# Will this change to a Trainium2 kernel pass its check?

The kernel runs 3 model parts in a row (gte, moonl, ernie) on the 8 cores of one Trainium2 chip. It is written with Tile and Bass and kept as a source tree under src/, which a build step joins into one file. The check builds it, runs it in the instruction-level simulator with the race detector on, and compares the outputs with a reference. The source before the change passes.

## The change

~~~diff
--- a/src/common/sems.py
+++ b/src/common/sems.py
@@ -6,10 +6,10 @@
     "sm", "rd", "dg", "st", "p", "pv", "ls", "nm",
     "nz", "ns", "nc", "nq", "ng", "nl", "nr", "nt", "no",
     "mtd", "op", "gt", "up", "ga", "hd", "dn", "pt", "su",
-    "ro", "mt8", "mtp", "mtc", "lt", "la", "lx", "lz", "ltt", "rk", "rq", "qx", "lp", "kn", "ke", "qo_d", "qo_a", "ko", "rx", "y1", "y3",
+    "ro", "mt8", "mtp", "mtc", "lt", "la", "lx", "lz", "ltt", "rk", "rq", "qx", "lp", "kn", "ke", "qo_d", "qo_a", "ko", "rx", "y1", "fp", "fs",
     "kp", "kev_a", "kev_d", "eq", "er", "erp", "es", "em", "emp", "ew", "ev", "en", "eo", "er2", "er3", "ex", "eg", "eh", "ed", "ef", "ey",
     "rwp", "rw",
-    "hi", "xa", "xx1", "xp1_1", "xp1_2", "xp1_3", "l0", "xk", "xl", "xn", "xr", "xm", "xx2", "xp2_1", "xp2_2", "xp2_3", "l1", "xy", "xo", "xh", "x2A", "xf", "sent",
+    "hi", "xa", "xx1", "xp1_1", "xp1_2", "xp1_3", "l0", "xk", "xl", "xn", "xr", "xm", "xx2", "xp2_1", "xp2_2", "xp2_3", "l1", "xe", "xy", "xo", "xh", "x2A", "xf", "sent",
     "s_mix", "s_x1", "s_part", "s_lat", "s_mmix", "s_h2", "s_mpart", "s_y",
     "done0", "done1", "done2",
 )
--- a/src/ernie/plan.py
+++ b/src/ernie/plan.py
@@ -10,7 +10,7 @@
 MLP = stack(W2, W3, ("ewo", (P, 8, 1024), BF), ("ewu", (P, 8, 384), BF))
 PARTNER = stack(moonl.BASE, moonl.ACT["x2"][0], ("x6", (P, 2, 8, 3), BF), ("xoR", (P, 8, 3), F32))
 ACTS = stack(
-    moonl.ACT["x2"][0], moonl.ACT["mact"][0],
+    KEYS["ewg"][0] + 6 * KB, W1,
     ("esq", (P, 2, 8, 3), BF), ("exg", (P, 2, 8, 3), F32), ("ers", (P, 6), F32), ("eh6", (P, 2, 8, 3), BF), ("qk", (P, 10, 6), F32), ("et", (P, 9, 6), F32), ("eq6", (P, 9, 6), BF),
     ("m1", (P, 48), F32), ("m2", (P, 48), F32), ("m3", (48, 1), F32), ("dg", (48, 48), BF), ("pT", (P, 11, 48), BF), ("pn", (P, 48), F32), ("pvn", (P, 48), F32), ("tot", (P, 48), F32),
     ("emix", (P, 48), BF), ("xoS", (P, 8, 3), F32), ("ex2", (P, 8, 3), F32), ("esq2", (P, 8, 3), BF), ("exg2", (P, 8, 3), F32), ("ers2", (P, 3), F32), ("eh2", (P, 8, 3), BF), ("h2A", (P, 8, 24), BF),
--- a/src/ernie/qkv.py
+++ b/src/ernie/qkv.py
@@ -5,7 +5,7 @@
 from src.common.stream import landed
 def act(k):
     act, e, s = k.nc.scalar, k.e, k.s
-    act.wait_ge(s.y3, 1)
+    act.wait_ge(s.fs, 4)
     act.wait_ge(s.xy, GOT)
     act.activation(e.esq[:], e.x6[:], ACT.Square).then_inc(s.nq, 1)
     act.wait_ge(s.ns, 7)
@@ -29,7 +29,7 @@
     pe.matmul(k.bank.f32(2, 54), k.c.swap_f[:], e.qk[:, 0:9].rearrange("p j n -> p (j n)"), start=True, stop=True).then_inc(s.erp, 1)
 def dve(k):
     dve, e, s = k.nc.vector, k.e, k.s
-    dve.wait_ge(s.y3, 1)
+    dve.wait_ge(s.fs, 4)
     dve.wait_ge(s.xy, GOT)
     dve.tensor_tensor(e.exg[:], e.x6[:], spread(cast(col(k, "ernie_g_a"), 3), 1, 2), op=ALU.mult).then_inc(s.ng, 1)
     dve.wait_ge(s.ng, 5)
--- /dev/null
+++ b/src/moonl/first.py
@@ -0,0 +1,36 @@
+from src.common import exchange
+from src.common.exchange import GOT
+from src.common.isa import ALU
+from src.moonl.config import CFG
+def out(k):
+    return k.bank.f32(0, 96).rearrange("p (m s n) -> p s m n", m=8, s=4)
+def pe(k):
+    pe, m, s = k.nc.tensor, k.m, k.s
+    pe.wait_ge(s.hd, 10)
+    for t in range(8):
+        for f, (_, n) in enumerate(CFG.TILES):
+            hid = m.mhid[:n, f].rearrange("p (s n) -> p s n", s=4)[:, :, 0:3]
+            last = pe.matmul(k.bank.f32(0, 96)[:, 12 * t : 12 * t + 12].rearrange("p (s n) -> p s n", s=4), m.mwd[:n, f, t * 128 : (t + 1) * 128], hid,
+                             start=f == 0, stop=f == len(CFG.TILES) - 1)
+    last.then_inc(s.fp, 1)
+def act(k):
+    act, m, s = k.nc.scalar, k.m, k.s
+    act.wait_ge(s.fp, 1)
+    act.copy(m.fpart[:], out(k)[:, 1:4]).then_inc(s.fp, 1)
+def dve(k):
+    dve, m, s = k.nc.vector, k.m, k.s
+    dve.wait_ge(s.fp, 2)
+    dve.tensor_tensor(m.fsum[:], out(k)[:, 0], m.x2[:, :, 0:3], op=ALU.add).then_inc(s.fs, 1)
+    dve.wait_ge(s.xe, 3 * GOT)
+    for j in range(3):
+        dve.wait_ge(s.fs, j + 1)
+        dve.tensor_tensor(k.e.x6[:, 0] if j == 2 else m.fsum[:], m.fsum[:], m.frecv[:, j], op=ALU.add).then_inc(s.fs, 1)
+def pool(k):
+    pool, m, s = k.nc.gpsimd, k.m, k.s
+    pool.wait_ge(s.fp, 2)
+    for x in range(1, 4):
+        exchange.to_die(k, m.frecv[:, x - 1], m.fpart[:, x - 1], x, s.xe, s.sent)
+def pool_on(k):
+    k.nc.gpsimd.wait_ge(k.s.fs, 4)
+    exchange.to_partner(k, k.e.x6[:, 1], k.e.x6[:, 0], k.s.xy, k.s.s_y)
+
--- a/src/moonl/mlp.py
+++ b/src/moonl/mlp.py
@@ -2,6 +2,7 @@
 from src.common.exchange import GOT
 from src.common.isa import ALU
 from src.common.stream import landed
+from src.moonl import first
 from src.moonl.config import CFG
 def pe(k):
     pe, m, s = k.nc.tensor, k.m, k.s
@@ -11,6 +12,7 @@
     pe.wait_ge(s.xx2, 3 * GOT)
     for g in range(4):
         mlp.up_pe(k, CFG, m.h2[:], m.mwg, m.mwu, g, 6)
+    first.pe(k)
     for slot in (1, 2, 3, 0):
         mlp.down_pe(k, CFG, m.mhid, m.mwd, slot, 6)
 def act(k):
@@ -19,22 +21,24 @@
     for g in range(4):
         mlp.up_act(k, CFG, m.mact, g, 6)
     act.preload_act_table_set(norms.TABLES)
+    first.act(k)
     mlp.parts_act(k, CFG, m.mpart, 4, 3)
 def dve(k):
     dve, m, s = k.nc.vector, k.m, k.s
-    x6 = k.e.x6
     for g in range(4):
         mlp.up_dve(k, CFG, m.mact, m.mhid, g, 6)
+    first.dve(k)
+def finish_dve(k):
+    dve, m, s = k.nc.vector, k.m, k.s
     mlp.sum_dve(k, m.x2[:].rearrange("p t n -> p (t n)"), m.mrecv, m.mu[:], (s.xp2_1, s.xp2_2, s.xp2_3), 3)
     dve.wait_ge(s.dn, 8)
-    first = lambda ap: ap.rearrange("p (t n) -> p t n", t=8)[:, :, 0:3]
-    dve.tensor_tensor(x6[:, 0], first(k.bank.f32(4, 512)), first(m.mu[:]), op=ALU.add).then_inc(s.y3, 1)
     dve.tensor_tensor(m.y1T[:].rearrange("p t n -> p (t n)"), k.bank.f32(4, 512), m.mu[:], op=ALU.add).then_inc(s.y1, 1)
 def pool(k):
     s = k.s
+    first.pool(k)
     for x, arrived in ((1, s.xp2_1), (2, s.xp2_2), (3, s.xp2_3)):
         k.nc.gpsimd.wait_ge(s.pt, 3 + x)
         exchange.to_die(k, k.m.mrecv[:, x - 1], k.m.mpart[:, x - 1], x, arrived, s.s_mpart)
-    k.nc.gpsimd.wait_ge(k.s.y3, 1)
-    exchange.to_partner(k, k.e.x6[:, 1], k.e.x6[:, 0], k.s.xy, k.s.s_y)
+        if x == 1:
+            first.pool_on(k)
 
--- a/src/moonl/plan.py
+++ b/src/moonl/plan.py
@@ -15,10 +15,10 @@
 ACT = stack(
     BASE, ACTS_END,
     ("mixR", (64, 8, 128), BF), ("x2", (P, 8, 64), F32), ("xg2", (P, 8, 64), F32), ("rs2", (P, 64), F32), ("h2", (P, 4, 8, 64), BF),
-    ("mact", (P, 2, 512), F32), ("mhid", (P, 6, 256), BF), ("mpart", (P, 3, 512), BF), ("mrecv", (P, 3, 512), BF), ("y1T", (P, 8, 64), BF),
+    ("mact", (P, 2, 512), F32), ("mhid", (P, 6, 256), BF), ("mpart", (P, 3, 512), BF), ("mrecv", (P, 3, 512), BF), ("fpart", (P, 3, 8, 3), F32), ("frecv", (P, 3, 8, 3), F32), ("fsum", (P, 8, 3), F32), ("y1T", (P, 8, 64), BF),
 )
 LATE = {**stack(ACT["xg2"][0], ACT["rs2"][0], ("mu", (P, 512), F32)), **stack(ACT["mact"][0], ACT["mhid"][0], ("mrows", (64, 1024), BF)),
-        **stack(ACT["mpart"][0], ACT["mrecv"][0], ("sq2", (P, 8, 64), BF)), **stack(ACT["mrecv"][0], ACT["y1T"][0], ("mixT", (P, 8, 64), BF))}
+        **stack(ACT["mpart"][0], ACT["mrecv"][0], ("sq2", (P, 8, 64), BF)), **stack(ACT["mrecv"][0], ACT["fpart"][0], ("mixT", (P, 8, 64), BF))}
 ACT_END = ACT["y1T"][0] + 1024
 PLAN = {**KEEP, **MLP, **OUT, **IN, **ATT, **ACT, **LATE}
 
--- a/src/schedule.py
+++ b/src/schedule.py
@@ -76,7 +76,7 @@
     m_rows.pool(k)
     e_oproj.pool(k)
     e_mlp.pool(k)
-    for sem, sends in ((s.s_mpart, 3), (s.s_y, 1), (s.sent, 7)):
+    for sem, sends in ((s.s_mpart, 3), (s.s_y, 1), (s.sent, 10)):
         nc.gpsimd.wait_ge(sem, sends * SENT)
 def pe(k):
     k.pid_pe = k.nc.tensor.partition_id()
@@ -141,6 +141,7 @@
     m_oproj.dve(k)
     m_mlp.dve(k)
     e_qkv.dve(k)
+    m_mlp.finish_dve(k)
     e_attn.dve(k)
     m_rows.dve(k)
     e_oproj.dve(k)
~~~

## Review

The diff moves a partial result for three columns through a new file, first.py. The question here is what order src/schedule.py gives to the tensor, scalar and vector engines around the changed functions.

~~~text
$ cat -n src/schedule.py | sed -n '80,155p'
80	        nc.gpsimd.wait_ge(sem, sends * SENT)
81	def pe(k):
82	    k.pid_pe = k.nc.tensor.partition_id()
83	    k.nc.tensor.wait_ge(k.s.ones, 1)
84	    warm.keep(k, 6, 7)
85	    g_turn.pe(k)
86	    g_qkv.pe(k)
87	    g_attn.pe(k, k.ga)
88	    g_turn.pe_own(k)
89	    params.pe(k)
90	    g_oproj.pe(k)
91	    g_mlp.pe(k)
92	    m_inp.pe(k)
93	    m_proj.pe(k)
94	    g_rows.pe(k)
95	    e_keys.pe(k)
96	    m_lift.pe(k)
97	    m_attn.pe(k, k.ma)
98	    m_oproj.pe(k)
99	    m_mlp.pe(k)
100	    e_qkv.pe(k)
101	    e_attn.pe(k)
102	    m_rows.pe(k)
103	    e_oproj.pe(k)
104	    e_mlp.pe(k)
105	    e_mlp.finish_pe(k)
106	def act(k):
107	    consts.act_loads(k)
108	    k.nc.scalar.preload_act_table_set("natural_log_exp_and_others")
109	    g_turn.act(k)
110	    g_qkv.act(k)
111	    attention.act(k, k.ga)
112	    g_turn.act_own(k)
113	    g_oproj.act(k)
114	    g_mlp.act(k)
115	    m_inp.act(k)
116	    m_proj.act(k)
117	    e_keys.act(k)
118	    m_lift.act(k)
119	    attention.act(k, k.ma)
120	    m_oproj.act(k)
121	    m_mlp.act(k)
122	    e_qkv.act(k)
123	    e_attn.act(k)
124	    e_oproj.act(k)
125	    e_mlp.act(k)
126	    e_mlp.finish_act(k)
127	def dve(k):
128	    k.pid_dve = k.nc.vector.partition_id()
129	    g_turn.dve(k)
130	    g_qkv.dve(k)
131	    attention.dve(k, k.ga)
132	    params.dve(k)
133	    g_oproj.dve(k)
134	    g_mlp.dve(k)
135	    m_inp.dve(k)
136	    m_proj.dve(k)
137	    g_rows.dve(k)
138	    e_keys.dve(k)
139	    m_lift.dve(k)
140	    attention.dve(k, k.ma)
141	    m_oproj.dve(k)
142	    m_mlp.dve(k)
143	    e_qkv.dve(k)
144	    e_attn.dve(k)
145	    m_rows.dve(k)
146	    e_oproj.dve(k)
147	    e_mlp.dve(k)
148	    e_mlp.finish_dve(k)
149	def run(tc, ins, outs):
150	    nc = tc.nc
151	    k = SimpleNamespace(tc=tc, nc=nc, ins=ins, outs=outs, s=sems.make(tc), bank=arena.Banks(nc), tables=consts.tables(nc))
152	    k.c, k.g, k.m, k.e = (arena.place(nc, p) for p in (consts.PLAN, g_plan.PLAN, m_plan.PLAN, e_plan.PLAN))
153	    s = k.s
154	    k.ga, k.ma = g_attn.describe(k), m_attn.describe(k)
155	    placed = [t[:] for part in (k.c, k.g, k.m, k.e) for t in vars(part).values()] + [k.bank.all[:]]
~~~

src/schedule.py lines 99 to 105, 121 to 126 and 142 to 148 give the order: m_mlp, then e_qkv, then later stages; finish_dve would follow e_qkv.dve. What does src/moonl/mlp.py do before the change?

~~~text
$ cat -n src/moonl/mlp.py | sed -n '1,50p'
1	from src.common import exchange, mlp, norms
2	from src.common.exchange import GOT
3	from src.common.isa import ALU
4	from src.common.stream import landed
5	from src.moonl.config import CFG
6	def pe(k):
7	    pe, m, s = k.nc.tensor, k.m, k.s
8	    for name in ("mwg", "mwu", "mwd"):
9	        landed(k, pe, name)
10	    pe.wait_ge(s.no, 5)
11	    pe.wait_ge(s.xx2, 3 * GOT)
12	    for g in range(4):
13	        mlp.up_pe(k, CFG, m.h2[:], m.mwg, m.mwu, g, 6)
14	    for slot in (1, 2, 3, 0):
15	        mlp.down_pe(k, CFG, m.mhid, m.mwd, slot, 6)
16	def act(k):
17	    act, m, s = k.nc.scalar, k.m, k.s
18	    act.preload_act_table(CFG.FUNC)
19	    for g in range(4):
20	        mlp.up_act(k, CFG, m.mact, g, 6)
21	    act.preload_act_table_set(norms.TABLES)
22	    mlp.parts_act(k, CFG, m.mpart, 4, 3)
23	def dve(k):
24	    dve, m, s = k.nc.vector, k.m, k.s
25	    x6 = k.e.x6
26	    for g in range(4):
27	        mlp.up_dve(k, CFG, m.mact, m.mhid, g, 6)
28	    mlp.sum_dve(k, m.x2[:].rearrange("p t n -> p (t n)"), m.mrecv, m.mu[:], (s.xp2_1, s.xp2_2, s.xp2_3), 3)
29	    dve.wait_ge(s.dn, 8)
30	    first = lambda ap: ap.rearrange("p (t n) -> p t n", t=8)[:, :, 0:3]
31	    dve.tensor_tensor(x6[:, 0], first(k.bank.f32(4, 512)), first(m.mu[:]), op=ALU.add).then_inc(s.y3, 1)
32	    dve.tensor_tensor(m.y1T[:].rearrange("p t n -> p (t n)"), k.bank.f32(4, 512), m.mu[:], op=ALU.add).then_inc(s.y1, 1)
33	def pool(k):
34	    s = k.s
35	    for x, arrived in ((1, s.xp2_1), (2, s.xp2_2), (3, s.xp2_3)):
36	        k.nc.gpsimd.wait_ge(s.pt, 3 + x)
37	        exchange.to_die(k, k.m.mrecv[:, x - 1], k.m.mpart[:, x - 1], x, arrived, s.s_mpart)
38	    k.nc.gpsimd.wait_ge(k.s.y3, 1)
39	    exchange.to_partner(k, k.e.x6[:, 1], k.e.x6[:, 0], k.s.xy, k.s.s_y)
~~~

The schedule puts the moonl MLP on the tensor, scalar and vector engines ahead of e_qkv. The question here is which banks, semaphores and counts the shared helpers in src/common/mlp.py use for up, down, parts and sum.

~~~text
$ cat -n src/common/mlp.py | sed -n '1,80p'
1	from src.common.isa import ALU
2	SLOTS = 4
3	def bank(k, cfg, b, g, j):
4	    n = SLOTS * cfg.TOK
5	    return k.bank.f32(b, n, rows=(0, cfg.TILES[cfg.GROUPS[g][0]][1]), at=j * n)
6	def whole(k, cfg, b, g):
7	    return k.bank.f32(b, len(cfg.GROUPS[g]) * SLOTS * cfg.TOK, rows=(0, cfg.TILES[cfg.GROUPS[g][0]][1]))
8	def up_pe(k, cfg, xp, wg, wu, g, g0):
9	    pe, s = k.nc.tensor, k.s
10	    if g >= 2:
11	        pe.wait_ge(s.hd, g0 + g - 1)
12	    for w, b, sem in ((wg, g % 2, s.gt), (wu, 2 + g % 2, s.up)):
13	        for j, f in enumerate(cfg.GROUPS[g]):
14	            first, n = cfg.TILES[f]
15	            out = bank(k, cfg, b, g, j).rearrange("p (s n) -> p s n", s=SLOTS)
16	            for t in range(cfg.KT):
17	                last = pe.matmul(out, w[:, t, first : first + n], xp[:, :, t, :], start=t == 0, stop=t == cfg.KT - 1)
18	        last.then_inc(sem, 1)
19	def up_act(k, cfg, buf, g, g0):
20	    act, s = k.nc.scalar, k.s
21	    src = whole(k, cfg, g % 2, g)
22	    act.wait_ge(s.gt, g0 + g + 1)
23	    if g >= 2:
24	        act.wait_ge(s.hd, g0 + g - 1)
25	    act.activation(buf[: src.shape[0], g % 2, : src.shape[1]], src, cfg.FUNC).then_inc(s.ga, 1)
26	def up_dve(k, cfg, buf, hid, g, g0):
27	    dve, s = k.nc.vector, k.s
28	    src, tiles = whole(k, cfg, 2 + g % 2, g), cfg.GROUPS[g]
29	    dve.wait_ge(s.up, g0 + g + 1)
30	    dve.wait_ge(s.ga, g0 + g + 1)
31	    out = hid[: src.shape[0], tiles[0] : tiles[-1] + 1, :].rearrange("p m n -> p (m n)")
32	    dve.tensor_tensor(out, buf[: src.shape[0], g % 2, : src.shape[1]], src, op=ALU.mult).then_inc(s.hd, 1)
33	def down_pe(k, cfg, hid, wd, slot, g0):
34	    pe, s = k.nc.tensor, k.s
35	    ps = k.bank.f32(4 + slot, cfg.KT * cfg.TOK)
36	    for g, tiles in enumerate(cfg.GROUPS):
37	        if slot == 1:
38	            pe.wait_ge(s.hd, g0 + g + 1)
39	        for f in tiles:
40	            n = cfg.TILES[f][1]
41	            for m in range(cfg.KT):
42	                last = pe.matmul(ps[:, m * cfg.TOK : (m + 1) * cfg.TOK], wd[:n, f, m * 128 : (m + 1) * 128], hid[:n, f, slot * cfg.TOK : (slot + 1) * cfg.TOK],
43	                                 start=f == 0 and m == 0, stop=f == len(cfg.TILES) - 1 and m == cfg.KT - 1)
44	    last.then_inc(s.dn, 1)
45	def parts_act(k, cfg, part, d0, p0):
46	    act, s = k.nc.scalar, k.s
47	    for x in range(1, SLOTS):
48	        act.wait_ge(s.dn, d0 + x)
49	        act.copy(part[:, x - 1], k.bank.f32(4 + x, cfg.KT * cfg.TOK)).then_inc(s.pt, 1)
50	def sum_dve(k, x, recv, u, arrived, u0):
51	    dve, s = k.nc.vector, k.s
52	    for j in range(SLOTS - 1):
53	        dve.wait_ge(arrived[j], 16)
54	        if j:
55	            dve.wait_ge(s.su, u0 + j)
56	        dve.tensor_tensor(u, u if j else x, recv[:, j], op=ALU.add).then_inc(s.su, 1)
57	    dve.wait_ge(s.su, u0 + SLOTS - 1)
~~~

The diff adds fpart, frecv and fsum ahead of y1T in moonl. The question here is which bounds and neighbours src/moonl/plan.py gives these tiles.

~~~text
$ cat -n src/moonl/plan.py | sed -n '1,40p'
1	from src.common.arena import ACTS, ACTS_END, END, KB, LAND, LAND_END, W1, W2, W3, stack
2	from src.common.isa import BF, F32, P
3	KEEP = stack(LAND + 16 * KB, LAND_END, ("land1", (64, 8, 1024), BF), ("latA", (P, 8, 2, 64), BF), ("krA", (96, 8, 64), BF), ("qA", (96, 8, 128), BF))
4	MLP = {**stack(W1, W2, ("mwd", (P, 6, 1024), BF)), **stack(W2, W3, ("mwg", (P, 8, 704), BF), ("mwu", (P, 8, 704), BF))}
5	OUT = stack(W3 + 34 * KB, END, ("mwo", (P, 8, 1024), BF))
6	IN = stack(W3, W3 + 34 * KB, ("wq9", (P, 9, 12, 128), BF), ("wkv", (P, 8, 288), BF), ("lift", (P, 2, 2, 128), BF), ("tab", (64, 2, 16), BF), ("tab8", (64, 2, 8, 16), BF))
7	BASE = ACTS + 1920 + 960 + 1536
8	ATT = stack(
9	    BASE, ACTS_END,
10	    ("msq", (P, 6, 64), BF), ("mxg", (P, 8, 64), F32), ("mrs", (P, 64), F32), ("h", (P, 8, 64), BF), ("csT", (P, 2, 64), BF), ("qn", (P, 8, 64), BF), ("qr", (P, 2, 2, 64), BF),
11	    ("mt", (P, 4, 2, 64), F32), ("kt", (64, 4, 16), F32), ("ss", (64, 1), F32), ("junk", (64, 256), BF), ("lat", (64, 256), BF), ("kr", (64, 32), BF), ("latT", (P, 2, 64), BF),
12	    ("krT", (96, 64), BF), ("latP", (P, 2, 512), BF), ("mq", (P, 2, 512), BF), ("mk", (P, 2, 512), BF), ("mv", (P, 4, 2, 65), BF), ("mpT", (P, 2, 4, 512), BF),
13	    ("mdiag", (P, 8, 128), BF), ("mmx", (P, 8), F32), ("mrc", (P, 2, 4), F32), ("mix", (P, 4, 128), BF),
14	)
15	ACT = stack(
16	    BASE, ACTS_END,
17	    ("mixR", (64, 8, 128), BF), ("x2", (P, 8, 64), F32), ("xg2", (P, 8, 64), F32), ("rs2", (P, 64), F32), ("h2", (P, 4, 8, 64), BF),
18	    ("mact", (P, 2, 512), F32), ("mhid", (P, 6, 256), BF), ("mpart", (P, 3, 512), BF), ("mrecv", (P, 3, 512), BF), ("y1T", (P, 8, 64), BF),
19	)
20	LATE = {**stack(ACT["xg2"][0], ACT["rs2"][0], ("mu", (P, 512), F32)), **stack(ACT["mact"][0], ACT["mhid"][0], ("mrows", (64, 1024), BF)),
21	        **stack(ACT["mpart"][0], ACT["mrecv"][0], ("sq2", (P, 8, 64), BF)), **stack(ACT["mrecv"][0], ACT["y1T"][0], ("mixT", (P, 8, 64), BF))}
22	ACT_END = ACT["y1T"][0] + 1024
23	PLAN = {**KEEP, **MLP, **OUT, **IN, **ATT, **ACT, **LATE}
~~~

The diff moves the start and end of the ernie ACTS stack. The question here is which tiles src/ernie/plan.py places around that range.

~~~text
$ cat -n src/ernie/plan.py | sed -n '1,50p'
1	from src.common.arena import END, KB, W0, W1, W2, W3, stack
2	from src.common.isa import BF, F32, P
3	from src.moonl import plan as moonl
4	LATER = moonl.KEEP["latA"][0]
5	KEEP = {**stack(LATER, LATER + 2 * KB, ("h2R", (24, 1024), BF)), **stack(LATER + 2 * KB, LATER + 5 * KB, ("parts", (P, 8, 192), BF)), **stack(LATER + 5 * KB, LATER + 6 * KB, ("x2A", (P, 8, 24), F32))}
6	KEYS = stack(W0, W1, ("kc", (P, 6, 11, 128), BF), ("ewg", (P, 8, 384), BF))
7	CACHE = stack(W3, W3 + 34 * KB, ("kT", (P, 66, 128), BF), ("vc", (P, 6, 11, 128), BF))
8	PROJ = stack(W3 + 34 * KB, END, ("ewq", (P, 8, 1024), BF))
9	SMALL = stack(W2 + 22 * KB + 512, W3, ("ewk", (P, 8, 128), BF), ("ewv", (P, 8, 128), BF), ("ewd", (P, 3, 1024), BF))
10	MLP = stack(W2, W3, ("ewo", (P, 8, 1024), BF), ("ewu", (P, 8, 384), BF))
11	PARTNER = stack(moonl.BASE, moonl.ACT["x2"][0], ("x6", (P, 2, 8, 3), BF), ("xoR", (P, 8, 3), F32))
12	ACTS = stack(
13	    moonl.ACT["x2"][0], moonl.ACT["mact"][0],
14	    ("esq", (P, 2, 8, 3), BF), ("exg", (P, 2, 8, 3), F32), ("ers", (P, 6), F32), ("eh6", (P, 2, 8, 3), BF), ("qk", (P, 10, 6), F32), ("et", (P, 9, 6), F32), ("eq6", (P, 9, 6), BF),
15	    ("m1", (P, 48), F32), ("m2", (P, 48), F32), ("m3", (48, 1), F32), ("dg", (48, 48), BF), ("pT", (P, 11, 48), BF), ("pn", (P, 48), F32), ("pvn", (P, 48), F32), ("tot", (P, 48), F32),
16	    ("emix", (P, 48), BF), ("xoS", (P, 8, 3), F32), ("ex2", (P, 8, 3), F32), ("esq2", (P, 8, 3), BF), ("exg2", (P, 8, 3), F32), ("ers2", (P, 3), F32), ("eh2", (P, 8, 3), BF), ("h2A", (P, 8, 24), BF),
17	    ("eact", (P, 72), F32), ("ehid", (P, 3, 24), BF), ("epart", (P, 192), BF), ("yT", (P, 8, 24), BF),
18	)
19	ROWS = {**stack(moonl.ACT["mhid"][0], moonl.ACT["mpart"][0], ("erows", (24, 1024), BF)), **stack(moonl.ACT["mact"][0] + 2 * KB, moonl.ACT["mhid"][0], ("hrow", (3, 1024), BF))}
20	PLAN = {**KEEP, **KEYS, **CACHE, **PROJ, **SMALL, **MLP, **PARTNER, **ACTS, **ROWS}
~~~

The diff changes the waits that open act and dve in e_qkv. The question here is which tiles and banks src/ernie/qkv.py writes while finish_dve is now still pending.

~~~text
$ cat -n src/ernie/qkv.py | sed -n '1,80p'
1	from src.common.consts import col
2	from src.common.exchange import GOT
3	from src.common.isa import ACT, ALU, cast, spread
4	from src.common.norms import act_rstd
5	from src.common.stream import landed
6	def act(k):
7	    act, e, s = k.nc.scalar, k.e, k.s
8	    act.wait_ge(s.y3, 1)
9	    act.wait_ge(s.xy, GOT)
10	    act.activation(e.esq[:], e.x6[:], ACT.Square).then_inc(s.nq, 1)
11	    act.wait_ge(s.ns, 7)
12	    act_rstd(k, k.bank.f32(0, 6), 1024, k.c.eps[:, 1:2], 4, e.ers[:])
13	def pe(k):
14	    pe, e, s = k.nc.tensor, k.e, k.s
15	    pe.wait_ge(s.nq, 5)
16	    for t in range(8):
17	        last = pe.matmul(k.bank.f32(0, 6).rearrange("p (s n) -> p s n", s=2), k.c.ones[:], e.esq[:, :, t, :], start=t == 0, stop=t == 7)
18	    last.then_inc(s.ns, 1)
19	    for name in ("ewk", "ewv", "ewq"):
20	        landed(k, pe, name)
21	    pe.wait_ge(s.no, 6)
22	    ps = k.bank.f32(1, 60).rearrange("p (j s n) -> p j s n", j=10, s=2)
23	    for j in range(10):
24	        w, first = ((e.ewq, 128 * j), (e.ewk, 0), (e.ewv, 0))[max(0, j - 7)]
25	        for t in range(8):
26	            last = pe.matmul(ps[:, j], w[:, t, first : first + 128], e.eh6[:, :, t, :], start=t == 0, stop=t == 7)
27	    last.then_inc(s.eq, 1)
28	    pe.wait_ge(s.er, 1)
29	    pe.matmul(k.bank.f32(2, 54), k.c.swap_f[:], e.qk[:, 0:9].rearrange("p j n -> p (j n)"), start=True, stop=True).then_inc(s.erp, 1)
30	def dve(k):
31	    dve, e, s = k.nc.vector, k.e, k.s
32	    dve.wait_ge(s.y3, 1)
33	    dve.wait_ge(s.xy, GOT)
34	    dve.tensor_tensor(e.exg[:], e.x6[:], spread(cast(col(k, "ernie_g_a"), 3), 1, 2), op=ALU.mult).then_inc(s.ng, 1)
35	    dve.wait_ge(s.ng, 5)
36	    dve.wait_ge(s.nr, 5)
37	    dve.tensor_tensor(e.eh6[:], e.exg[:], spread(e.ers[:].rearrange("p (s n) -> p s n", s=2), 2, 8), op=ALU.mult).then_inc(s.no, 1)
38	    dve.wait_ge(s.eq, 1)
39	    dve.tensor_copy(e.qk[:].rearrange("p j n -> p (j n)"), k.bank.f32(1, 60)).then_inc(s.er, 1)
40	    dve.wait_ge(s.er, 1)
41	    dve.tensor_scalar(e.et[:], e.qk[:, 0:9], k.c.ecs[:, 0:1], None, op0=ALU.mult).then_inc(s.er, 1)
42	    dve.wait_ge(s.er, 2)
43	    dve.wait_ge(s.erp, 1)
44	    dve.scalar_tensor_tensor(e.eq6[:].rearrange("p j n -> p (j n)"), k.bank.f32(2, 54), k.c.ecs[:, 1:2], e.et[:].rearrange("p j n -> p (j n)"), op0=ALU.mult, op1=ALU.add).then_inc(s.er, 1)
~~~

finish_dve reads bank 4, mu, x2 and mrecv after e_qkv.dve. Hazards named: bank 4 reuse, the moved ACTS bytes below W1, and capacity. Which banks and waits does src/ernie/attn.py have?

~~~text
$ cat -n src/ernie/attn.py | sed -n '1,80p'
1	from src.common.isa import ACT, ALU, AX, spread
2	from src.common.stream import landed
3	from src.ernie.config import COLS, NK, SCALE, SEQ, SPLIT
4	PARTS = ((3, 0, SPLIT), (4, SPLIT, NK - SPLIT))
5	def bank(k, part):
6	    b, _, n = PARTS[part]
7	    return k.bank.f32(b, COLS * n).rearrange("p (t c) -> p t c", c=COLS)
8	def pe(k):
9	    pe, e, s = k.nc.tensor, k.e, k.s
10	    pe.wait_ge(s.er, 3)
11	    pe.wait_ge(s.kev_d, 9)
12	    pe.wait_ge(s.kev_a, 8)
13	    new = k.bank.f32(5, COLS)
14	    for j in range(SEQ):
15	        q = e.eq6[:, 0:8, j]
16	        pe.matmul(new[:, 8 * j : 8 * j + 8], e.eq6[:, 8, j : j + 1].to_broadcast([128, 128]), q, start=j == 0, stop=j == SEQ - 1)
17	    for part, (_, first, n) in enumerate(PARTS):
18	        for t in range(n):
19	            for j in range(SEQ):
20	                last = pe.matmul(bank(k, part)[:, t, 8 * j : 8 * j + 8], e.kT[:, 11 * j + first + t, :], e.eq6[:, 0:8, j], start=t == 0 and j == 0, stop=t == n - 1 and j == SEQ - 1)
21	        last.then_inc(s.es, 1)
22	    pe.wait_ge(s.em, 4)
23	    pe.transpose(k.bank.f32(6, 128, rows=(0, COLS)), e.m1[:], k.c.id_f[:]).then_inc(s.emp, 1)
24	    pe.wait_ge(s.em, 6)
25	    for part, (_, _, n) in enumerate(PARTS):
26	        pe.matmul(bank(k, part), k.c.ones[:COLS, :], spread(e.dg[:], 1, n), start=False, stop=True, skip_group_check=True).then_inc(s.emp, 1)
27	    pe.matmul(new, k.c.ones[:COLS, :], e.dg[:], start=False, stop=True, skip_group_check=True).then_inc(s.emp, 1)
28	    landed(k, pe, "vc")
29	    pe.wait_ge(s.ew, 2)
30	    for t in range(NK):
31	        last = pe.matmul(k.bank.f32(0, COLS), k.c.ones[:], e.pT[:, t, :], start=t == 0, stop=t == NK - 1)
32	    last.then_inc(s.ev, 1)
33	    for j in range(SEQ):
34	        for t in range(NK):
35	            last = pe.matmul(k.bank.f32(1, COLS)[:, 8 * j : 8 * j + 8], e.vc[:, j, t, :], e.pT[:, t, 8 * j : 8 * j + 8], start=t == 0, stop=t == NK - 1)
36	    last.then_inc(s.ev, 1)
37	def act(k):
38	    act, e, s = k.nc.scalar, k.e, k.s
39	    for part, (_, first, n) in enumerate(PARTS):
40	        act.wait_ge(s.emp, 2 + part)
41	        act.activation(e.pT[:, first : first + n, :], bank(k, part), ACT.Exp, scale=SCALE).then_inc(s.ew, 1)
42	    act.wait_ge(s.emp, 4)
43	    act.activation(e.pn[:], k.bank.f32(5, COLS), ACT.Exp, scale=SCALE).then_inc(s.ew, 1)
44	def dve(k):
45	    dve, e, s = k.nc.vector, k.e, k.s
46	    for part, dst in enumerate((e.m1, e.m2)):
47	        dve.wait_ge(s.es, part + 1)
48	        dve.tensor_reduce(dst[:], bank(k, part).rearrange("p t c -> p c t"), axis=AX.X, op=ALU.max).then_inc(s.em, 1)
49	    dve.wait_ge(s.em, 1)
50	    dve.tensor_tensor(e.m1[:], e.m1[:], k.bank.f32(5, COLS), op=ALU.max).then_inc(s.em, 1)
51	    dve.wait_ge(s.em, 3)
52	    dve.tensor_tensor(e.m1[:], e.m1[:], e.m2[:], op=ALU.max).then_inc(s.em, 1)
53	    dve.wait_ge(s.emp, 1)
54	    dve.tensor_reduce(e.m3[:], k.bank.f32(6, 128, rows=(0, COLS)), axis=AX.X, op=ALU.max).then_inc(s.em, 1)
55	    dve.wait_ge(s.em, 5)
56	    dve.tensor_scalar(e.dg[:], k.c.id[:COLS, :COLS], e.m3[:], -1.0, op0=ALU.mult, op1=ALU.mult).then_inc(s.em, 1)
57	    groups = lambda ap: ap.rearrange("p (j g) -> p j g", g=8)
58	    dve.wait_ge(s.ew, 3)
59	    dve.tensor_tensor(groups(e.pvn[:]), groups(e.pn[:]), spread(e.qk[:, 9, :], 2, 8), op=ALU.mult).then_inc(s.en, 1)
60	    dve.wait_ge(s.ev, 1)
61	    dve.tensor_tensor(e.tot[:], k.bank.f32(0, COLS), e.pn[:], op=ALU.add).then_inc(s.en, 1)
62	    dve.wait_ge(s.en, 2)
63	    dve.reciprocal(e.tot[:], e.tot[:]).then_inc(s.en, 1)
64	    dve.wait_ge(s.ev, 2)
65	    dve.tensor_tensor(e.pvn[:], k.bank.f32(1, COLS), e.pvn[:], op=ALU.add).then_inc(s.en, 1)
66	    dve.wait_ge(s.en, 4)
67	    dve.tensor_tensor(e.emix[:], e.pvn[:], e.tot[:], op=ALU.mult).then_inc(s.en, 1)
~~~

ACTS moves to end at W1, after kc and ewg. The question here is what values W0, W1, ACTS and ACTS_END have and how stack in src/common/arena.py checks and aligns tiles.

~~~text
$ cat -n src/common/arena.py | sed -n '1,70p'
1	from types import SimpleNamespace
2	from src.common.isa import BF, F32, P
3	KB = 1024
4	CONST, CONST_END = 16 * KB, 21 * KB
5	LAND, LAND_END = 21 * KB, 58 * KB
6	ACTS, ACTS_END = 58 * KB, 97 * KB
7	W0, W1, W2, W3, END = 97 * KB, 125 * KB, 137 * KB, 171 * KB, 223 * KB + 512
8	BANK = 512
9	def place(nc, plan):
10	    return SimpleNamespace(**{n: nc.alloc_sbuf_tensor_at(n, list(shape), dtype, offset=off) for n, (off, shape, dtype) in plan.items()})
11	def stack(start, end, *items):
12	    plan, at = {}, start
13	    for name, shape, dtype in items:
14	        size = 4 if dtype == F32 else 2
15	        for n in shape[1:]:
16	            size *= n
17	        plan[name] = (at, shape, dtype)
18	        at += (size + 31) // 32 * 32
19	    assert at <= end, (items[0][0], at, end)
20	    return plan
21	class Banks:
22	    def __init__(self, nc):
23	        self.all = nc.alloc_psum_tensor("banks", [P, 8 * BANK], F32)
24	    def f32(self, bank, cols, rows=(0, P), at=0):
25	        return self.all[rows[0]:rows[1], bank * BANK + at : bank * BANK + at + cols]
26	    def bf(self, bank, cols, rows=(0, P), at=0):
27	        return self.all[rows[0]:rows[1], bank * BANK + at // 2 : bank * BANK + (at + cols) // 2].bitcast(BF)
~~~

e_attn.pe writes banks 5, 3 and 4 after er 3, kev_d 9 and kev_a 8. The question here is which lines of src/ increment or wait on er, kev_d, kev_a, y1, su and dn.

~~~text
$ grep -rnE 's\.(er|kev_d|kev_a|y1|su|dn|es|em)\b|SPLIT|COLS =|NK =' src
src/gte/mlp.py:37:    dve.wait_ge(s.dn, 4)
src/ernie/config.py:2:COLS = SEQ * GROUP
src/ernie/config.py:3:NK = 11
src/ernie/config.py:4:SPLIT = 6
src/ernie/attn.py:3:from src.ernie.config import COLS, NK, SCALE, SEQ, SPLIT
src/ernie/attn.py:4:PARTS = ((3, 0, SPLIT), (4, SPLIT, NK - SPLIT))
src/ernie/attn.py:10:    pe.wait_ge(s.er, 3)
src/ernie/attn.py:11:    pe.wait_ge(s.kev_d, 9)
src/ernie/attn.py:12:    pe.wait_ge(s.kev_a, 8)
src/ernie/attn.py:21:        last.then_inc(s.es, 1)
src/ernie/attn.py:22:    pe.wait_ge(s.em, 4)
src/ernie/attn.py:24:    pe.wait_ge(s.em, 6)
src/ernie/attn.py:47:        dve.wait_ge(s.es, part + 1)
src/ernie/attn.py:48:        dve.tensor_reduce(dst[:], bank(k, part).rearrange("p t c -> p c t"), axis=AX.X, op=ALU.max).then_inc(s.em, 1)
src/ernie/attn.py:49:    dve.wait_ge(s.em, 1)
src/ernie/attn.py:50:    dve.tensor_tensor(e.m1[:], e.m1[:], k.bank.f32(5, COLS), op=ALU.max).then_inc(s.em, 1)
src/ernie/attn.py:51:    dve.wait_ge(s.em, 3)
src/ernie/attn.py:52:    dve.tensor_tensor(e.m1[:], e.m1[:], e.m2[:], op=ALU.max).then_inc(s.em, 1)
src/ernie/attn.py:54:    dve.tensor_reduce(e.m3[:], k.bank.f32(6, 128, rows=(0, COLS)), axis=AX.X, op=ALU.max).then_inc(s.em, 1)
src/ernie/attn.py:55:    dve.wait_ge(s.em, 5)
src/ernie/attn.py:56:    dve.tensor_scalar(e.dg[:], k.c.id[:COLS, :COLS], e.m3[:], -1.0, op0=ALU.mult, op1=ALU.mult).then_inc(s.em, 1)
src/ernie/qkv.py:28:    pe.wait_ge(s.er, 1)
src/ernie/qkv.py:39:    dve.tensor_copy(e.qk[:].rearrange("p j n -> p (j n)"), k.bank.f32(1, 60)).then_inc(s.er, 1)
src/ernie/qkv.py:40:    dve.wait_ge(s.er, 1)
src/ernie/qkv.py:41:    dve.tensor_scalar(e.et[:], e.qk[:, 0:9], k.c.ecs[:, 0:1], None, op0=ALU.mult).then_inc(s.er, 1)
src/ernie/qkv.py:42:    dve.wait_ge(s.er, 2)
src/ernie/qkv.py:44:    dve.scalar_tensor_tensor(e.eq6[:].rearrange("p j n -> p (j n)"), k.bank.f32(2, 54), k.c.ecs[:, 1:2], e.et[:].rearrange("p j n -> p (j n)"), op0=ALU.mult, op1=ALU.add).then_inc(s.er, 1)
src/ernie/keys.py:13:            pe.wait_ge(s.kev_a if g % 2 else s.kev_d, g // 2 - 1)
src/ernie/keys.py:23:    take(k, k.nc.scalar, k.nc.scalar.copy, k.s.kev_a, 1)
src/ernie/keys.py:25:    take(k, k.nc.vector, k.nc.vector.tensor_copy, k.s.kev_d, 0)
src/moonl/mlp.py:29:    dve.wait_ge(s.dn, 8)
src/moonl/mlp.py:32:    dve.tensor_tensor(m.y1T[:].rearrange("p t n -> p (t n)"), k.bank.f32(4, 512), m.mu[:], op=ALU.add).then_inc(s.y1, 1)
src/moonl/rows.py:4:    pe.wait_ge(s.y1, 1)
src/schedule.py:36:    items += [gate(s.s_part, 3 * SENT)] + [gate(s.dn, 4)] + e_loads.keys(k)
src/common/arena.py:8:BANK = 512
src/common/mlp.py:44:    last.then_inc(s.dn, 1)
src/common/mlp.py:48:        act.wait_ge(s.dn, d0 + x)
src/common/mlp.py:55:            dve.wait_ge(s.su, u0 + j)
src/common/mlp.py:56:        dve.tensor_tensor(u, u if j else x, recv[:, j], op=ALU.add).then_inc(s.su, 1)
src/common/mlp.py:57:    dve.wait_ge(s.su, u0 + SLOTS - 1)
~~~

src/ernie/attn.py lines 17 to 21 write bank 4 with no wait on y1 shown. The question here is whether run in src/schedule.py adds any order between engines beyond the semaphores.

~~~text
$ cat -n src/schedule.py | sed -n '149,190p'
149	def run(tc, ins, outs):
150	    nc = tc.nc
151	    k = SimpleNamespace(tc=tc, nc=nc, ins=ins, outs=outs, s=sems.make(tc), bank=arena.Banks(nc), tables=consts.tables(nc))
152	    k.c, k.g, k.m, k.e = (arena.place(nc, p) for p in (consts.PLAN, g_plan.PLAN, m_plan.PLAN, e_plan.PLAN))
153	    s = k.s
154	    k.ga, k.ma = g_attn.describe(k), m_attn.describe(k)
155	    placed = [t[:] for part in (k.c, k.g, k.m, k.e) for t in vars(part).values()] + [k.bank.all[:]]
156	    rows = {s.done0: k.g.land0[:], s.done1: k.m.land1[:]}
157	    done = {(sem, 1): [t] for sem, t in rows.items()} | {(s.done2, 2): [t for t in placed if all(t.tensor.name != r.tensor.name for r in rows.values())]}
158	    with tc.tile_critical(name="layers", done=done):
159	        for program in (sp, pool, pe, act, dve):
160	            program(k)
161	    out = outs[0][:, :].rearrange("(j r) d -> j r d", r=8)
162	    with tc.If(k.pid == 0):
163	        nc.sync.dma_start(out[16:80], k.g.land0[0:64])
164	        nc.sync.dma_start(out[0:16], k.g.land0[64:80])
165	        nc.sync.dma_start(outs[1][:, :].rearrange("(i r) d -> i r d", r=8), k.m.land1[:])
166	    nc.scalar.dma_start(outs[2][:, :], k.e.erows[:])
~~~

The question here is which waits and banks m_rows has in src/moonl/rows.py.

~~~text
$ cat -n src/moonl/rows.py | sed -n '1,40p'
1	from src.common import exchange
2	def pe(k):
3	    pe, m, s = k.nc.tensor, k.m, k.s
4	    pe.wait_ge(s.y1, 1)
5	    for t in range(8):
6	        last = pe.transpose(k.bank.bf(7, 1024, rows=(0, 64))[:, t * 128 : t * 128 + 128], m.y1T[:, t, :], k.c.id[:])
7	    last.then_inc(s.rwp, 1)
8	def dve(k):
9	    dve, m, s = k.nc.vector, k.m, k.s
10	    dve.wait_ge(s.rwp, 2)
11	    dve.tensor_copy(m.mrows[:], k.bank.bf(7, 1024, rows=(0, 64))).then_inc(s.rw, 1)
12	    dve.wait_ge(s.rw, 3)
13	    dve.tensor_copy(m.land1[:, 0, :], m.mrows[:]).then_inc(s.rw, 1)
14	def pool(k):
15	    k.nc.gpsimd.wait_ge(k.s.rw, 3)
16	    exchange.to_first(k, [k.m.land1[:, r, :] for r in range(8)], k.m.mrows[:], k.s.l1)
~~~

src/ernie/attn.py waits on er, kev_d and kev_a before bank 4; src/moonl/rows.py line 4 holds the one wait on y1, after e_attn.pe. In the printed lines, run adds no order between the instructions inside its tile_critical section. Does the check report bank 4?

## Verdict

1. The change computes three columns early in bank 0, sends x6 early, moves ACTS, and puts the mu sum and the y1T read of bank 4 in finish_dve, after e_qkv.dve.
2. Before, mlp.py line 32 read bank 4 ahead of e_qkv.dve on the vector engine, so er 3 ordered that read before e_attn.pe.
3. Now er reaches 3 at qkv.py line 44, before finish_dve. attn.py lines 10 to 12 wait on er, kev_d and kev_a; lines 17 to 20 write bank 4 (PARTS, line 4). The wait on y1 is in rows.py line 4, later on the tensor engine. Nothing orders the y1T read before those writes: this fires.
4. Bank 0: hd 10 precedes first.pe; e_qkv.pe waits nq 5, after fs 4. Closed.
5. Capacity: ACTS holds 5312 bytes in the 5632 left below W1 (28672 - 16896 - 6144). x2 and mu stay free of it. Closed.
6. No cycle seen: first.pool sends before pool_on waits on fs 4.
7. Step 3 weighs most: a data race on bank 4.

Forecast: data race.

## The check

~~~text
tile_stack_gte_moonl_ernie.py: 44 modules, 1752 lines
E   concourse.bass_interp.WorkerRaceCondition: Worker process crashed during simulation: 1 (exit code 1), 2 (exit code 1), 3 (exit code 1), 4 (exit code 1), 7 (exit code 1), 8 (exit code 1)
E   Worker 1 raised bass_rust.PsumBankConflict: PSUM bank conflict (core 0): DVE READ(banks) and the earlier PE WRITE(banks) both use PSUM bank 4, partitions 0-31, and nothing orders them: the earlier instruction is PE instruction #1428 and engine DVE is only synchronized with PE instructions through #1356. Two engines may not access one 2048-byte PSUM bank within the same 32-partition quadrant at the same time, reads included and whether or not their bytes overlap (here partitions 0-127 on PE and 0-127 on DVE): the bank is one single-ported RAM per partition and the hardware does not arbitrate. On trn2 the NEFF runs to completion and NRT reports TRAINIUM_NC_ERROR_TYPE_PSUM_COLLISION (NRT_EXEC_COMPLETED_WITH_ERR, code 1004), a colliding read can return corrupted data and a colliding Activation or DVE write is mostly dropped; measured for every pairing of a PE write, an Activation read or write and a DVE read or write in one block, clean across quadrants and across banks. Order the two with a semaphore wait, or put them on different banks. (neuron-cc's scheduler fences such pairs, in 
E   Prior Instruction I-8400 :  PE Matmult out=[dt.float32@banks_set+2280:[[4096, 128], [1, 8]]] in=[dt.bfloat16@timed_kernel/eq6_234_set+5:[[54, 128], [6, 8]], dt.bfloat16@timed_kernel/kT_218_set+8320:[[8448, 128], [1, 128]]] start_tensor_calc=False stop_tensor_calc=True tile_size=(128, 128) tile_position=(0, 0)  update:S[es]++1 layer=timed_kernel
E   Current Instruction I-9220 : DVE TensorTensor wait:S[dn]>=8 out=[dt.bfloat16@timed_kernel/y1T_208_set:[[512, 128], [1, 512]]] in=[dt.float32@banks_set+2048:[[4096, 128], [1, 512]], dt.float32@timed_kernel/mu_209_set:[[512, 128], [1, 512]]] op=AluOpType.add  update:S[y1]++1 layer=timed_kernel
E   Prior WRITE AP: PhysicalAccessPattern(ap=[[4096, 128], [1, 8]], offset=2280, dtype=dt.float32, dynamic_ap_info=None, memref='banks', memsetref='banks_set', shape_register=None, bass_ap=None)
E   Current READ AP: PhysicalAccessPattern(ap=[[4096, 128], [1, 512]], offset=2048, dtype=dt.float32, dynamic_ap_info=None, memref='banks', memsetref='banks_set', shape_register=None, bass_ap=None)
E   Prior Instruction Traceback:
E     File "test_sim_stack_gte_moonl_ernie.py", line 1161, in test_tile_stack_gte_moonl_ernie
E       _rtest()
E     File "test_sim_stack_gte_moonl_ernie.py", line 867, in test_tile_stack_gte_moonl_ernie
E       _ret = tile_stack_gte_moonl_ernie_kernel(tc, ins, outs)
E     File "src/main.py:6, in tile_stack_gte_moonl_ernie_kernel
E       schedule__run(tc, ins, outs)
E     File "src/schedule.py:161, in schedule__run
E       program(k)
E     File "src/schedule.py:101, in schedule__pe
E       ernie_attn__pe(k)
E     File "src/ernie/attn.py:20, in ernie_attn__pe
E       last = pe.matmul(ernie_attn__bank(k, part)[:, t, 8 * j : 8 * j + 8], e.kT[:, 11 * j + first + t, :], e.eq6[:, 0:8, j], start=t == 0 and j == 0, stop=t == n - 1 and j == ernie_config__SEQ - 1)
E   Current Instruction Traceback:
E     File "test_sim_stack_gte_moonl_ernie.py", line 1161, in test_tile_stack_gte_moonl_ernie
E       _rtest()
E     File "test_sim_stack_gte_moonl_ernie.py", line 867, in test_tile_stack_gte_moonl_ernie
E       _ret = tile_stack_gte_moonl_ernie_kernel(tc, ins, outs)
E     File "src/main.py:6, in tile_stack_gte_moonl_ernie_kernel
E       schedule__run(tc, ins, outs)
E     File "src/schedule.py:161, in schedule__run
E       program(k)
E     File "src/schedule.py:144, in schedule__dve
E       moonl_mlp__finish_dve(k)
E     File "src/moonl/mlp.py:35, in moonl_mlp__finish_dve
E       dve.tensor_tensor(m.y1T[:].rearrange("p t n -> p (t n)"), k.bank.f32(4, 512), m.mu[:], op=common_isa__ALU.add).then_inc(s.y1, 1)
E   (The other workers' errors are in this exception's `raised`, and on stderr.)
1 failed
~~~

## Finding the cause

The check reported a PsumBankConflict on bank 4, attn.py line 20 against the y1T read. Bank 2 might take the second score part, as qkv.py line 44 reads it before er 3. Which lines of src/ernie address banks by number, and does any later one use bank 2?

~~~text
$ grep -rnE 'bank\.(f32|bf)|PARTS|bank\(k' src/ernie
src/ernie/mlp.py:12:        out = k.bank.f32(bank, 72).rearrange("p (f n) -> p f n", f=FT)
src/ernie/mlp.py:18:    y = k.bank.f32(6, 192).rearrange("p (t n) -> p t n", t=8)
src/ernie/mlp.py:27:    act.activation(e.eact[:], k.bank.f32(4, 72), ACT.Silu).then_inc(s.eh, 1)
src/ernie/mlp.py:29:    act.copy(e.epart[:], k.bank.f32(6, 192)).then_inc(s.ed, 1)
src/ernie/mlp.py:34:    dve.tensor_tensor(e.ehid[:].rearrange("p f n -> p (f n)"), e.eact[:], k.bank.f32(5, 72), op=ALU.mult).then_inc(s.eh, 1)
src/ernie/mlp.py:53:        last = pe.matmul(k.bank.f32(7, 192), k.c.id[:], e.parts[:, r, :], start=r == 0, stop=r == 7)
src/ernie/mlp.py:58:            last = pe.transpose(k.bank.bf(half, 512, rows=(0, 24))[:, t * 128 : t * 128 + 128], e.yT[:, 4 * half + t, :], k.c.id[:])
src/ernie/mlp.py:65:    dve.tensor_tensor(out, k.bank.f32(7, 192).rearrange("p (t r i) -> p t r i", t=8, r=8), e.x2A[:].rearrange("p r (t i) -> p t r i", t=8), op=ALU.add).then_inc(s.ey, 1)
src/ernie/mlp.py:67:    dve.tensor_copy(e.erows[:, 0:512], k.bank.bf(0, 512, rows=(0, 24))).then_inc(s.done2, 1)
src/ernie/mlp.py:71:    act.copy(e.erows[:, 512:1024], k.bank.bf(1, 512, rows=(0, 24))).then_inc(s.done2, 1)
src/ernie/attn.py:4:PARTS = ((3, 0, SPLIT), (4, SPLIT, NK - SPLIT))
src/ernie/attn.py:5:def bank(k, part):
src/ernie/attn.py:6:    b, _, n = PARTS[part]
src/ernie/attn.py:7:    return k.bank.f32(b, COLS * n).rearrange("p (t c) -> p t c", c=COLS)
src/ernie/attn.py:13:    new = k.bank.f32(5, COLS)
src/ernie/attn.py:17:    for part, (_, first, n) in enumerate(PARTS):
src/ernie/attn.py:20:                last = pe.matmul(bank(k, part)[:, t, 8 * j : 8 * j + 8], e.kT[:, 11 * j + first + t, :], e.eq6[:, 0:8, j], start=t == 0 and j == 0, stop=t == n - 1 and j == SEQ - 1)
src/ernie/attn.py:23:    pe.transpose(k.bank.f32(6, 128, rows=(0, COLS)), e.m1[:], k.c.id_f[:]).then_inc(s.emp, 1)
src/ernie/attn.py:25:    for part, (_, _, n) in enumerate(PARTS):
src/ernie/attn.py:26:        pe.matmul(bank(k, part), k.c.ones[:COLS, :], spread(e.dg[:], 1, n), start=False, stop=True, skip_group_check=True).then_inc(s.emp, 1)
src/ernie/attn.py:31:        last = pe.matmul(k.bank.f32(0, COLS), k.c.ones[:], e.pT[:, t, :], start=t == 0, stop=t == NK - 1)
src/ernie/attn.py:35:            last = pe.matmul(k.bank.f32(1, COLS)[:, 8 * j : 8 * j + 8], e.vc[:, j, t, :], e.pT[:, t, 8 * j : 8 * j + 8], start=t == 0, stop=t == NK - 1)
src/ernie/attn.py:39:    for part, (_, first, n) in enumerate(PARTS):
src/ernie/attn.py:41:        act.activation(e.pT[:, first : first + n, :], bank(k, part), ACT.Exp, scale=SCALE).then_inc(s.ew, 1)
src/ernie/attn.py:43:    act.activation(e.pn[:], k.bank.f32(5, COLS), ACT.Exp, scale=SCALE).then_inc(s.ew, 1)
src/ernie/attn.py:48:        dve.tensor_reduce(dst[:], bank(k, part).rearrange("p t c -> p c t"), axis=AX.X, op=ALU.max).then_inc(s.em, 1)
src/ernie/attn.py:50:    dve.tensor_tensor(e.m1[:], e.m1[:], k.bank.f32(5, COLS), op=ALU.max).then_inc(s.em, 1)
src/ernie/attn.py:54:    dve.tensor_reduce(e.m3[:], k.bank.f32(6, 128, rows=(0, COLS)), axis=AX.X, op=ALU.max).then_inc(s.em, 1)
src/ernie/attn.py:61:    dve.tensor_tensor(e.tot[:], k.bank.f32(0, COLS), e.pn[:], op=ALU.add).then_inc(s.en, 1)
src/ernie/attn.py:65:    dve.tensor_tensor(e.pvn[:], k.bank.f32(1, COLS), e.pvn[:], op=ALU.add).then_inc(s.en, 1)
src/ernie/qkv.py:12:    act_rstd(k, k.bank.f32(0, 6), 1024, k.c.eps[:, 1:2], 4, e.ers[:])
src/ernie/qkv.py:17:        last = pe.matmul(k.bank.f32(0, 6).rearrange("p (s n) -> p s n", s=2), k.c.ones[:], e.esq[:, :, t, :], start=t == 0, stop=t == 7)
src/ernie/qkv.py:22:    ps = k.bank.f32(1, 60).rearrange("p (j s n) -> p j s n", j=10, s=2)
src/ernie/qkv.py:29:    pe.matmul(k.bank.f32(2, 54), k.c.swap_f[:], e.qk[:, 0:9].rearrange("p j n -> p (j n)"), start=True, stop=True).then_inc(s.erp, 1)
src/ernie/qkv.py:39:    dve.tensor_copy(e.qk[:].rearrange("p j n -> p (j n)"), k.bank.f32(1, 60)).then_inc(s.er, 1)
src/ernie/qkv.py:44:    dve.scalar_tensor_tensor(e.eq6[:].rearrange("p j n -> p (j n)"), k.bank.f32(2, 54), k.c.ecs[:, 1:2], e.et[:].rearrange("p j n -> p (j n)"), op0=ALU.mult, op1=ALU.add).then_inc(s.er, 1)
src/ernie/oproj.py:8:    return k.bank.f32(2, 48).rearrange("p (t n) -> p t n", t=8)
src/ernie/oproj.py:19:        last = pe.matmul(k.bank.f32(3, 3), k.c.ones[:], e.esq2[:, t, :], start=t == 0, stop=t == 7)
src/ernie/oproj.py:23:        last = pe.transpose(k.bank.bf(4, 1024, rows=(0, 3))[:, t * 128 : t * 128 + 128], e.eh2[:, t, :], k.c.id[:])
src/ernie/oproj.py:27:        last = pe.transpose(k.bank.bf(5, 192)[:, 24 * t : 24 * t + 24], e.h2R[:, t * 128 : t * 128 + 128], k.c.id[:24, :24])
(47 lines in all)
~~~

The attention stage is followed by m_rows and then e_oproj on the tensor engine. The question here is what src/ernie/oproj.py waits for before its first bank writes.

~~~text
$ cat -n src/ernie/oproj.py | sed -n '1,62p'
1	from src.common import exchange
2	from src.common.consts import col
3	from src.common.exchange import GOT
4	from src.common.isa import ACT, ALU, cast, spread
5	from src.common.norms import act_rstd
6	from src.common.stream import landed
7	def out(k):
8	    return k.bank.f32(2, 48).rearrange("p (t n) -> p t n", t=8)
9	def pe(k):
10	    pe, e, s = k.nc.tensor, k.e, k.s
11	    landed(k, pe, "ewo")
12	    pe.wait_ge(s.en, 5)
13	    for m in range(8):
14	        for g in range(8):
15	            last = pe.matmul(out(k)[:, m, :], e.ewo[:, g, m * 128 : m * 128 + 128], e.emix[:, g::8], start=g == 0, stop=g == 7)
16	    last.then_inc(s.eo, 1)
17	    pe.wait_ge(s.nq, 6)
18	    for t in range(8):
19	        last = pe.matmul(k.bank.f32(3, 3), k.c.ones[:], e.esq2[:, t, :], start=t == 0, stop=t == 7)
20	    last.then_inc(s.ns, 1)
21	    pe.wait_ge(s.no, 7)
22	    for t in range(8):
23	        last = pe.transpose(k.bank.bf(4, 1024, rows=(0, 3))[:, t * 128 : t * 128 + 128], e.eh2[:, t, :], k.c.id[:])
24	    last.then_inc(s.er2, 1)
25	    pe.wait_ge(s.xh, GOT)
26	    for t in range(8):
27	        last = pe.transpose(k.bank.bf(5, 192)[:, 24 * t : 24 * t + 24], e.h2R[:, t * 128 : t * 128 + 128], k.c.id[:24, :24])
28	    last.then_inc(s.er2, 1)
29	def act(k):
30	    act, e, s = k.nc.scalar, k.e, k.s
31	    act.wait_ge(s.ex, 3)
32	    act.activation(e.esq2[:], e.ex2[:], ACT.Square).then_inc(s.nq, 1)
33	    act.wait_ge(s.ns, 8)
34	    act_rstd(k, k.bank.f32(3, 3), 1024, k.c.eps[:, 1:2], 5, e.ers2[:])
35	def dve(k):
36	    dve, e, s = k.nc.vector, k.e, k.s
37	    dve.wait_ge(s.eo, 1)
38	    dve.tensor_copy(e.xoS[:], out(k)[:, :, 3:6]).then_inc(s.ex, 1)
39	    dve.tensor_tensor(e.ex2[:], out(k)[:, :, 0:3], e.x6[:, 0], op=ALU.add).then_inc(s.ex, 1)
40	    dve.wait_ge(s.ex, 2)
41	    dve.wait_ge(s.xo, GOT)
42	    dve.tensor_tensor(e.ex2[:], e.ex2[:], e.xoR[:], op=ALU.add).then_inc(s.ex, 1)
43	    dve.wait_ge(s.ex, 3)
44	    dve.tensor_tensor(e.exg2[:], e.ex2[:], cast(col(k, "ernie_g_m"), 3), op=ALU.mult).then_inc(s.ng, 1)
45	    dve.tensor_copy(e.x2A[:, 0, :], e.ex2[:].rearrange("p t n -> p (t n)")).then_inc(s.ef, 1)
46	    dve.wait_ge(s.ng, 6)
47	    dve.wait_ge(s.nr, 6)
48	    dve.tensor_tensor(e.eh2[:], e.exg2[:], spread(e.ers2[:], 1, 8), op=ALU.mult).then_inc(s.no, 1)
49	    dve.wait_ge(s.er2, 1)
50	    dve.tensor_copy(e.hrow[:], k.bank.bf(4, 1024, rows=(0, 3))).then_inc(s.er3, 1)
51	    dve.wait_ge(s.er2, 2)
52	    dve.tensor_copy(e.h2A[:].rearrange("p t n -> p (t n)"), k.bank.bf(5, 192)).then_inc(s.er3, 1)
53	def pool(k):
54	    pool, e, s = k.nc.gpsimd, k.e, k.s
55	    flat = lambda t: t[:].rearrange("p t n -> p (t n)")
56	    pool.wait_ge(s.ex, 1)
57	    exchange.to_partner(k, e.xoR[:], e.xoS[:], s.xo, s.sent)
58	    pool.wait_ge(s.er3, 1)
59	    exchange.to_all(k, e.h2R[:], e.hrow[:], s.xh, s.sent, "repeat", "R i n -> S (R i) n")
60	    exchange.to_first(k, [e.x2A[:, r, :] for r in range(8)], flat(e.ex2), s.x2A)
~~~

src/ernie/oproj.py line 8 uses bank 2 after en 5, which follows ew 3 and so both exponent reads. Bank 2 is read at qkv.py line 44 before er 3. Does the check pass when the second score part lies in bank 2?

PsumBankConflict on core 0: the vector engine's y1T read of bank 4 (src/moonl/mlp.py line 35, reached from src/schedule.py line 144) and the score matmuls into bank 4 (src/ernie/attn.py line 20) are unordered. The added m_mlp.finish_dve(k) after e_qkv.dve puts the read behind the third increment of er at qkv.py line 44, which is what e_attn.pe waits for; in the old order the read came before it. y1 is awaited in rows.py line 4, after e_attn.pe. Bank 2 is free at er 3: its last reader is qkv.py line 44. The next writer, oproj.py line 15, waits on en 5, whose chain in attn.py lines 58 to 67 starts at ew 3, after both exponent reads. Part 1 thus fits there, and no wait is added.

~~~diff
--- a/src/ernie/attn.py
+++ b/src/ernie/attn.py
@@ -1,7 +1,7 @@
 from src.common.isa import ACT, ALU, AX, spread
 from src.common.stream import landed
 from src.ernie.config import COLS, NK, SCALE, SEQ, SPLIT
-PARTS = ((3, 0, SPLIT), (4, SPLIT, NK - SPLIT))
+PARTS = ((3, 0, SPLIT), (2, SPLIT, NK - SPLIT))
 def bank(k, part):
     b, _, n = PARTS[part]
     return k.bank.f32(b, COLS * n).rearrange("p (t c) -> p t c", c=COLS)
~~~

The conflict on bank 4 should go away, because its next writer, oproj.py line 23, waits on no 7, which the vector engine gives after finish_dve. The check likely passes; the remaining doubt is the earlier partner write of x6 over mixR.

~~~text
tile_stack_gte_moonl_ernie.py: 44 modules, 1752 lines
Relative error of output 0 in the simulator: 3.685e-03
Relative error of output 1 in the simulator: 6.470e-03
Relative error of output 2 in the simulator: 8.091e-03
1 passed
~~~

## Why

The change put m_mlp.finish_dve(k) after e_qkv.dve(k) in src/schedule.py. Its y1T addition in src/moonl/mlp.py reads bank 4, and e_attn.pe in src/ernie/attn.py writes score matmuls into bank 4 after waiting for er 3, kev_d 9 and kev_a 8. The third increment of er, at src/ernie/qkv.py line 44, now comes ahead of that read, and y1 is awaited in src/moonl/rows.py, after e_attn.pe. The run raised PsumBankConflict on bank 4 for this pair; with the second score part in bank 2 and finish_dve left in place, the check passed.

In these runs, the y1T read of bank 4 held ahead of the er increments in e_qkv.dve, conflicted behind them while score matmuls used bank 4, and held behind them once those matmuls used bank 2.

Read before the verdict: src/schedule.py:80-155, src/moonl/mlp.py:1-50, src/common/mlp.py:1-80, src/moonl/plan.py:1-40, src/ernie/plan.py:1-50, src/ernie/qkv.py:1-80, src/ernie/attn.py:1-80, src/common/arena.py:1-70, src/schedule.py:149-190, src/moonl/rows.py:1-40.
